# Will this change to a Trainium2 kernel pass its check?

The kernel runs 3 model parts in a row (dcn, ernie, nllbd) on the 8 cores of one Trainium2 chip. It is written with Tile and Bass and kept as a source tree under src/, which a build step joins into one file. The check builds it, runs it in the instruction-level simulator with the race detector on, and compares the outputs with a reference. The source before the change passes.

## The change

~~~diff
--- a/src/ernie/out.py
+++ b/src/ernie/out.py
@@ -1,4 +1,5 @@
 from src.common.matmul import accumulate
+from src.common.order import mark
 from src.common.shapes import BF16, F32, P
 def block(k, ex, b):
     nc, parts, mid, rows = k.nc, k.arena[f"ernie.d_all{b}"], k.arena[f"ernie.mid{b}"], k.arena[f"ernie.y{b}"]
@@ -7,7 +8,8 @@
     yT = k.tmp([P, 8, 2, 16], BF16, "yT")
     for odd in range(2):
         pick = lambda ap: ap.rearrange("p (c t two) -> p c t two", c=8, two=2)[:, :, :, odd]
-        nc.vector.tensor_add(yT[:, :, odd, :], pick(acc[:]), pick(mid[:]))
+        inst = nc.vector.tensor_add(yT[:, :, odd, :], pick(acc[:]), pick(mid[:]))
+    mark(k, f"out{b}", inst)
     yield
     ps = k.arena.bank("tp", [32, 8, P], BF16)
     for c in range(8):
--- a/src/ernie/plan.py
+++ b/src/ernie/plan.py
@@ -2,44 +2,48 @@
 from src.common.shapes import F32, P
 from src.common.stream import Load
 from src.ernie.config import BLOCKS, TOKENS
+START = ("nllbd.memory", "ernie.attn1", "tail1")
+ATTN = ("ernie.attn0", "ernie.attn1", "tail2")
+MIXED = ("ernie.attn0", "tail1", "tail2")
+MID = ("ernie.attn1", "tail2", "tail2")
+FFN = ("ernie.ffn0", "tail2", "tail3")
+OUT = ("ernie.ffn0", "tail3", "tail3")
 COLUMNS = [("ernie_g_a", 8), ("ernie_g_m", 8)]
 ROWS = []
 LOADS = [
-    Load("ernie.w_q", "ernie_w_q", (P, 8, 256), "dcn.cross1", "ernie.ffn0", after="c1"),
-    Load("ernie.w_k", "ernie_w_k", (P, 8, P), "dcn.cross1", "ernie.ffn0", after="c1"),
-    Load("ernie.w_v", "ernie_w_v", (P, 8, P), "dcn.cross1", "ernie.ffn0", after="c1"),
-    Load("ernie.w_o", "ernie_w_o", (P, 2, 1024), "dcn.cross1", "ernie.attn2", after="c1"),
-    Load("ernie.w_gate", "ernie_w_gate", (P, 8, 384), "ernie.attn0", "ernie.ffn2", after="qkv0"),
-    Load("ernie.w_up", "ernie_w_up", (P, 8, 384), "ernie.attn0", "ernie.ffn2", after="qkv0"),
-    Load("ernie.w_down", "ernie_w_down", (P, 3, 1024), "ernie.attn0", "ernie.ffn2", after="qkv0"),
+    Load("ernie.w_q", "ernie_w_q", (P, 8, 256), "dcn.cross1", "tail1", after="c1"),
+    Load("ernie.w_k", "ernie_w_k", (P, 8, P), "dcn.cross1", "tail1", after="c1"),
+    Load("ernie.w_v", "ernie_w_v", (P, 8, P), "dcn.cross1", "tail1", after="c1"),
+    Load("ernie.w_o", "ernie_w_o", (P, 2, 1024), "dcn.cross1", "tail2", after="c1"),
+    Load("ernie.w_gate", "ernie_w_gate", (P, 8, 384), "ernie.attn0", "tail3", after="qkv0"),
+    Load("ernie.w_up", "ernie_w_up", (P, 8, 384), "ernie.attn0", "tail3", after="qkv0"),
+    Load("ernie.w_down", "ernie_w_down", (P, 3, 1024), "ernie.attn0", "tail3", after="qkv0"),
 ]
-LAST = "ernie.out2"
-WOVEN = ("nllbd.memory", "ernie.attn0", "ernie.ffn0")
 BUFFERS = [b for load in LOADS for b in load.buffers()] + [
     Buf("ernie.angles", (P, 2, 6, 64), "start", "dcn.deep2"),
     *(Buf(f"ernie.angles{i}", (P, 6, 64, 2), "dcn.deep2", "dcn.deep2") for i in range(2)),
-    Buf("ernie.cos", (P, TOKENS), "dcn.deep2", "ernie.ffn0"),
-    Buf("ernie.sin", (P, TOKENS), "dcn.deep2", "ernie.ffn0"),
-    Buf("ernie.x", (P, 8, P), "dcn.hand", "ernie.mid2"),
-    Buf("ernie.kT", (P, TOKENS), "ernie.attn0", "ernie.attn2"),
-    Buf("ernie.v", (P, 6, P), "ernie.attn0", "ernie.attn2"),
+    Buf("ernie.cos", (P, TOKENS), "dcn.deep2", "tail1"),
+    Buf("ernie.sin", (P, TOKENS), "dcn.deep2", "tail1"),
+    Buf("ernie.x", (P, 8, P), "dcn.hand", "tail2"),
+    Buf("ernie.kT", (P, TOKENS), "nllbd.memory", "tail2"),
+    Buf("ernie.v", (P, 6, P), "nllbd.memory", "tail2"),
 ]
 for b in range(BLOCKS):
     BUFFERS += [
-        Buf(f"ernie.raw{b}", (P, 4, 256), WOVEN[b], WOVEN[b] if b == 2 else f"ernie.attn{b}"),
-        Buf(f"ernie.q{b}", (P, 2, 256), WOVEN[b], f"ernie.attn{b}"),
-        Buf(f"ernie.mix{b}", (P, 2, 256), f"ernie.attn{b}", f"ernie.attn{b}"),
-        *(Buf(f"ernie.probs{b}{h}", (P, 256 * b + 256), f"ernie.attn{b}", f"ernie.attn{b}") for h in range(2)),
-        *(Buf(f"ernie.probsT{b}{l}", (P, 2 * b + 2, 2, P), f"ernie.attn{b}", f"ernie.attn{b}") for l in range(2)),
-        Buf(f"ernie.in{b}", (P, 256), "dcn.hand", "ernie.ffn0"),
-        Buf(f"ernie.in_all{b}", (P, 8, 256), "dcn.hand", f"ernie.attn{b}"),
-        Buf(f"ernie.o_send{b}", (P, 8, 256), f"ernie.attn{b}", LAST if b else "ernie.ffn0"),
-        Buf(f"ernie.o_all{b}", (P, 8, 256), "dcn.hand", f"ernie.mid{b}"),
-        Buf(f"ernie.mid{b}", (P, 256), f"ernie.mid{b}", f"ernie.out{b}", F32),
-        Buf(f"ernie.h{b}", (P, 256), f"ernie.mid{b}", LAST),
-        Buf(f"ernie.h_all{b}", (P, 8, 256), "dcn.hand", f"ernie.ffn{b}"),
-        Buf(f"ernie.d_send{b}", (P, 8, 256), f"ernie.ffn{b}", LAST),
-        Buf(f"ernie.d_all{b}", (P, 8, 256), "dcn.hand", f"ernie.out{b}"),
-        Buf(f"ernie.y{b}", (32, 1024), f"ernie.out{b}", LAST),
+        Buf(f"ernie.in{b}", (P, 256), "dcn.hand", "ernie.attn1"),
+        Buf(f"ernie.in_all{b}", (P, 8, 256), "dcn.hand", START[b]),
+        Buf(f"ernie.raw{b}", (P, 4, 256), START[b], START[b]),
+        Buf(f"ernie.q{b}", (P, 2, 256), START[b], MIXED[b]),
+        *(Buf(f"ernie.probs{b}{h}", (P, 256 * b + 256), ATTN[b], MIXED[b]) for h in range(2)),
+        *(Buf(f"ernie.probsT{b}{l}", (P, 2 * b + 2, 2, P), ATTN[b], MIXED[b]) for l in range(2)),
+        Buf(f"ernie.mix{b}", (P, 2, 256), ATTN[b], MIXED[b]),
+        Buf(f"ernie.o_send{b}", (P, 8, 256), MIXED[b], FFN[b]),
+        Buf(f"ernie.o_all{b}", (P, 8, 256), "dcn.hand", MID[b]),
+        Buf(f"ernie.mid{b}", (P, 256), MID[b], OUT[b], F32),
+        Buf(f"ernie.h{b}", (P, 256), MID[b], "tail1" if b == 0 else "tail3"),
+        Buf(f"ernie.h_all{b}", (P, 8, 256), "dcn.hand", FFN[b]),
+        Buf(f"ernie.d_send{b}", (P, 8, 256), FFN[b], "tail2" if b == 0 else "tail3"),
+        Buf(f"ernie.d_all{b}", (P, 8, 256), "dcn.hand", OUT[b]),
+        Buf(f"ernie.y{b}", (32, 1024), OUT[b], "tail2" if b == 0 else "tail3"),
     ]
 
--- a/src/main.py
+++ b/src/main.py
@@ -19,7 +19,7 @@
 def tile_stack_dcn_ernie_nllbd_kernel(tc, ins, outs):
     last = ORDER[-1][-1]
     bufs = BUFFERS + consts.buffers(last)
-    bufs += Vectors.buffers("early", "start", "dcn.x", last) + Vectors.buffers("late", "ernie.attn1", "ernie.attn1", last)
+    bufs += Vectors.buffers("early", "start", "dcn.x", last) + Vectors.buffers("late", "ernie.attn1", "ernie.ffn0", last)
     with (
         tc.sbuf_pool(name="arena", bufs=1) as sbuf,
         tc.sbuf_pool(name="work", bufs=2) as work,
--- a/src/nllbd/flow.py
+++ b/src/nllbd/flow.py
@@ -1,18 +1,12 @@
 from src.nllbd import attn_out, cross_attn, ffn, out, self_attn
-def layer(k, ex, at):
-    at("nllbd.self")
+def layer(k, ex):
     yield from self_attn.mix(k, ex)
     yield
-    at("nllbd.self_out")
     yield from attn_out.add(k, ex, "o", "nllbd.mix_all", "nllbd.x", "nllbd.x1")
-    at("nllbd.cross")
     yield from cross_attn.mix(k, ex)
     yield
-    at("nllbd.cross_out")
     yield from attn_out.add(k, ex, "co", "nllbd.cmix_all", "nllbd.x1", "nllbd.x2")
-    at("nllbd.ffn")
     yield from ffn.partial(k, ex)
     yield
-    at("nllbd.out")
     yield from out.output(k, ex)
 
--- a/src/nllbd/plan.py
+++ b/src/nllbd/plan.py
@@ -8,38 +8,38 @@
 EARLY_COLUMNS = [("nllbd_b_ck", 1)]
 EARLY_ROWS = [[("nllbd_b_cv", 0)]]
 LOADS = [
-    Load("nllbd.mem", "nllbd_mem", (P, 3, 1024), "ernie.attn0", "ernie.attn0", after="qkv0"),
-    Load("nllbd.w_ck", "nllbd_w_ck", (P, 8, P), "ernie.attn0", "ernie.attn1", after="qkv0"),
-    Load("nllbd.w_cv", "nllbd_w_cv", (P, 8, P), "ernie.attn0", "ernie.attn1", after="qkv0"),
-    Load("nllbd.w_q", "nllbd_w_q", (P, 8, P), "ernie.attn0", "nllbd.self", after="qkv0"),
-    Load("nllbd.w_k", "nllbd_w_k", (P, 8, P), "ernie.attn0", "nllbd.self", after="qkv0"),
-    Load("nllbd.w_v", "nllbd_w_v", (P, 8, P), "ernie.attn0", "nllbd.self", after="qkv0"),
-    Load("nllbd.w_o", "nllbd_w_o", (P, 8, P), "ernie.attn0", "nllbd.self_out", after="qkv0"),
-    Load("nllbd.w_cq", "nllbd_w_cq", (P, 8, P), "ernie.attn0", "nllbd.cross", after="qkv0"),
-    Load("nllbd.w_co", "nllbd_w_co", (P, 8, P), "ernie.attn0", "nllbd.cross_out", after="qkv0"),
-    Load("nllbd.w_up", "nllbd_w_up", (P, 8, 512), "ernie.ffn0", "nllbd.ffn", after="ffn0"),
-    Load("nllbd.w_down", "nllbd_w_down", (P, 4, 1024), "ernie.ffn0", "nllbd.ffn", after="ffn0"),
+    Load("nllbd.mem", "nllbd_mem", (P, 3, 1024), "ernie.attn0", "ernie.ffn0", after="qkv0"),
+    Load("nllbd.w_ck", "nllbd_w_ck", (P, 8, P), "ernie.attn0", "ernie.ffn0", after="qkv0"),
+    Load("nllbd.w_cv", "nllbd_w_cv", (P, 8, P), "ernie.attn0", "ernie.ffn0", after="qkv0"),
+    Load("nllbd.w_q", "nllbd_w_q", (P, 8, P), "ernie.attn0", "tail2", after="qkv0"),
+    Load("nllbd.w_k", "nllbd_w_k", (P, 8, P), "ernie.attn0", "tail2", after="qkv0"),
+    Load("nllbd.w_v", "nllbd_w_v", (P, 8, P), "ernie.attn0", "tail2", after="qkv0"),
+    Load("nllbd.w_o", "nllbd_w_o", (P, 8, P), "ernie.attn0", "tail2", after="qkv0"),
+    Load("nllbd.w_cq", "nllbd_w_cq", (P, 8, P), "ernie.attn0", "tail3", after="qkv0"),
+    Load("nllbd.w_co", "nllbd_w_co", (P, 8, P), "ernie.attn0", "tail3", after="qkv0"),
+    Load("nllbd.w_up", "nllbd_w_up", (P, 8, 512), "ernie.out0", "tail3", after="out0"),
+    Load("nllbd.w_down", "nllbd_w_down", (P, 4, 1024), "ernie.out0", "tail3", after="out0"),
 ]
 BUFFERS = [b for load in LOADS for b in load.buffers()] + [
-    Buf("nllbd.memT", (P, 8, MEMORY), "nllbd.memory", "ernie.attn1"),
-    Buf("nllbd.kcT", (P, MEMORY), "nllbd.memory", "nllbd.cross"),
-    Buf("nllbd.vc", (P, 3, P), "nllbd.memory", "nllbd.cross"),
-    Buf("nllbd.x", (P, 1024), "dcn.hand", "nllbd.self_out"),
-    Buf("nllbd.q", (P, 2, N), "nllbd.memory", "nllbd.cross"),
-    Buf("nllbd.mix", (P, N), "nllbd.self", "nllbd.self_out"),
-    Buf("nllbd.mix_all", (P, 8, N), "dcn.hand", "nllbd.self_out"),
-    Buf("nllbd.o", (N, P), "nllbd.self_out", "nllbd.self_out"),
-    Buf("nllbd.o_all", (N, 8, P), "dcn.hand", "nllbd.self_out"),
-    Buf("nllbd.x1", (N, 1024), "nllbd.self_out", "nllbd.cross_out", F32),
-    Buf("nllbd.cmix", (P, N), "nllbd.cross", "nllbd.cross_out"),
-    Buf("nllbd.cmix_all", (P, 8, N), "dcn.hand", "nllbd.cross_out"),
-    Buf("nllbd.co", (N, P), "nllbd.cross_out", "nllbd.cross_out"),
-    Buf("nllbd.co_all", (N, 8, P), "dcn.hand", "nllbd.cross_out"),
-    Buf("nllbd.x2", (N, 1024), "nllbd.cross_out", "nllbd.out", F32),
-    Buf("nllbd.part", (N, 8, P), "nllbd.ffn", "nllbd.out"),
-    Buf("nllbd.part_all", (N, 8, P), "dcn.hand", "nllbd.out"),
-    Buf("nllbd.sum", (N, P), "nllbd.out", "nllbd.out", F32),
-    Buf("nllbd.sum_all", (N, 8, P), "dcn.hand", "nllbd.out", F32),
-    Buf("nllbd.y", (N, 1024), "nllbd.out", "nllbd.out"),
+    Buf("nllbd.memT", (P, 8, MEMORY), "ernie.attn1", "ernie.ffn0"),
+    Buf("nllbd.kcT", (P, MEMORY), "ernie.attn1", "tail3"),
+    Buf("nllbd.vc", (P, 3, P), "ernie.attn1", "tail3"),
+    Buf("nllbd.x", (P, 1024), "dcn.hand", "tail2"),
+    Buf("nllbd.q", (P, 2, N), "tail1", "tail3"),
+    Buf("nllbd.mix", (P, N), "tail1", "tail3"),
+    Buf("nllbd.mix_all", (P, 8, N), "dcn.hand", "tail2"),
+    Buf("nllbd.o", (N, P), "tail1", "tail3"),
+    Buf("nllbd.o_all", (N, 8, P), "dcn.hand", "tail2"),
+    Buf("nllbd.x1", (N, 1024), "tail1", "tail3", F32),
+    Buf("nllbd.cmix", (P, N), "tail2", "tail3"),
+    Buf("nllbd.cmix_all", (P, 8, N), "dcn.hand", "tail3"),
+    Buf("nllbd.co", (N, P), "tail2", "tail3"),
+    Buf("nllbd.co_all", (N, 8, P), "dcn.hand", "tail3"),
+    Buf("nllbd.x2", (N, 1024), "tail2", "tail3", F32),
+    Buf("nllbd.part", (N, 8, P), "tail3", "tail3"),
+    Buf("nllbd.part_all", (N, 8, P), "dcn.hand", "tail3"),
+    Buf("nllbd.sum", (N, P), "tail3", "tail3", F32),
+    Buf("nllbd.sum_all", (N, 8, P), "dcn.hand", "tail3", F32),
+    Buf("nllbd.y", (N, 1024), "tail3", "tail3"),
 ]
 
--- a/src/schedule.py
+++ b/src/schedule.py
@@ -11,10 +11,8 @@
 from src.nllbd import flow as nllbd
 from src.nllbd import memory
 ORDER = [
-    ("start", "dcn.x"), ("dcn.deep1",), ("dcn.deep2",), ("dcn.cross1",), ("dcn.out",), ("dcn.hand",), ("nllbd.memory",), ("ernie.attn0",),
-    ("ernie.attn1", "ernie.mid0"), ("ernie.ffn0", "ernie.mid1"),
-    ("ernie.attn2", "ernie.out0", "ernie.ffn1", "ernie.mid2", "ernie.out1", "ernie.ffn2", "ernie.out2", "nllbd.self", "nllbd.self_out",
-     "nllbd.cross", "nllbd.cross_out", "nllbd.ffn", "nllbd.out"),
+    ("start", "dcn.x"), ("dcn.deep1",), ("dcn.deep2",), ("dcn.cross1",), ("dcn.out",), ("dcn.hand",), ("nllbd.memory",),
+    ("ernie.attn0",), ("ernie.attn1",), ("ernie.ffn0", "ernie.out0"), ("tail1",), ("tail2",), ("tail3",),
 ]
 def _start(k):
     k.nc.scalar.preload_act_table_set("natural_log_exp_and_others")
@@ -66,23 +64,23 @@
         )
         _second_block(k, ex, w)
         _third_block(k, ex, w)
-        w.add(n=nllbd.layer(k, ex, at))
-        w.play("am am am aq aq A O")
+        w.add(n=nllbd.layer(k, ex))
+        w.play("A O")
         at("ernie.attn1")
         k.late.load(k.nc.sync)
-        w.play("q Q b m b M x b X b B T")
+        w.play("qq m xX Q mm bb f")
+        at("ernie.ffn0")
+        k.late.turn()
+        w.play("ff F M bbb pP")
+        at("ernie.out0")
         hand.gather(k, ex, 0)
-        k.late.turn()
-        w.play("f")
-        at("ernie.ffn0")
-        w.play("ff r fffF rr R y Y")
+        w.play("B T n rr n rr n R n cc n y n Y c n cc n C gg n")
         hand.gather(k, ex, 1)
-        w.play("pP")
+        w.play("u n u n U n gg n gg n zG n Z")
         hand.gather(k, ex, 2)
-        at("ernie.out0")
-        w.play("cc n g n c n n c n c n gg C n uu U g n g n n g n n G n Z n")
+        w.play("v n vv n v n s vv SV n")
         hand.gather(k, ex, 3)
-        w.play("s S n vv n v n v n vv V n h H N")
+        w.play("hH N")
         w.finish()
 def _second_block(k, ex, w):
     w.add(
~~~

## Review

The change moves lifetimes to coarse phases named tail1 to tail3 and reweaves the play strings. The question for src/schedule.py is what each letter stands for and where each phase begins.

~~~text
$ cat -n src/schedule.py | sed -n '1,80p'
1	from src.common import consts
2	from src.common.exchange import opened
3	from src.common.fibers import Weave, run
4	from src.common.shapes import BF16
5	from src.dcn import cross, deep, hand
6	from src.dcn import out as dcn_out
7	from src.dcn import x as dcn_x
8	from src.ernie import attention, attn_out, ffn, mid, qkv, rope
9	from src.ernie import out as ernie_out
10	from src.ernie.config import BLOCKS
11	from src.nllbd import flow as nllbd
12	from src.nllbd import memory
13	ORDER = [
14	    ("start", "dcn.x"), ("dcn.deep1",), ("dcn.deep2",), ("dcn.cross1",), ("dcn.out",), ("dcn.hand",), ("nllbd.memory",), ("ernie.attn0",),
15	    ("ernie.attn1", "ernie.mid0"), ("ernie.ffn0", "ernie.mid1"),
16	    ("ernie.attn2", "ernie.out0", "ernie.ffn1", "ernie.mid2", "ernie.out1", "ernie.ffn2", "ernie.out2", "nllbd.self", "nllbd.self_out",
17	     "nllbd.cross", "nllbd.cross_out", "nllbd.ffn", "nllbd.out"),
18	]
19	def _start(k):
20	    k.nc.scalar.preload_act_table_set("natural_log_exp_and_others")
21	    k.stream.advance("start")
22	    dcn_x.load_die(k)
23	    k.vec.load(k.nc.scalar)
24	    rope.load(k)
25	    k.stream.advance("dcn.x")
26	    consts.build(k)
27	    dcn_x.load_own(k)
28	def _dcn(k, at):
29	    received = [k.arena[f"dcn.{n}"][:] for n in ("z_all", "part_all0", "part_all1")]
30	    with opened(k, len(received), received, dies_only=True) as ex:
31	        dcn_x.turn_die(k)
32	        k.vec.turn()
33	        cross.first(k, ex)
34	        at("dcn.deep1")
35	        deep.first(k)
36	        dcn_x.turn_own(k)
37	        deep.second(k, ex)
38	        rope.tables(k)
39	        cross.begin(k)
40	        dcn_out.gain(k)
41	        run(cross.second(k))
42	        at("dcn.cross1")
43	        for half in range(2):
44	            deep.reduce(k, half)
45	        return dcn_out.output(k, cross.third(k))
46	def _received(k):
47	    names = ["nllbd.x"] + [f"nllbd.{n}_all" for n in ("mix", "o", "cmix", "co", "part", "sum")]
48	    names += [f"ernie.{n}_all{b}" for n in ("in", "o", "h", "d") for b in range(BLOCKS)]
49	    return [k.arena[n][:] for n in names] + [t[:, :] for t in (*k.y0_all, *k.y1_all)]
50	def _layers(k, at, ss):
51	    k.y0_all = [k.nc.dram_tensor(f"y0_all{j}", [256, 1024], BF16) for j in range(hand.PIECES)]
52	    k.y1_all = [k.nc.dram_tensor(f"y1_all{b}", [256, 1024], BF16) for b in range(BLOCKS)]
53	    at("dcn.hand")
54	    with opened(k, len(_received(k)), _received(k)) as ex:
55	        hand.send(k, ex, ss)
56	        at("nllbd.memory")
57	        run(qkv.block(k, 0))
58	        at("ernie.attn0")
59	        w = Weave(
60	            m=memory.keys_values(k),
61	            a=attention.block(k, 0),
62	            o=attn_out.block(k, ex, 0),
63	            x=mid.block(k, ex, 0),
64	            f=ffn.block(k, ex, 0),
65	            p=ernie_out.block(k, ex, 0),
66	        )
67	        _second_block(k, ex, w)
68	        _third_block(k, ex, w)
69	        w.add(n=nllbd.layer(k, ex, at))
70	        w.play("am am am aq aq A O")
71	        at("ernie.attn1")
72	        k.late.load(k.nc.sync)
73	        w.play("q Q b m b M x b X b B T")
74	        hand.gather(k, ex, 0)
75	        k.late.turn()
76	        w.play("f")
77	        at("ernie.ffn0")
78	        w.play("ff r fffF rr R y Y")
79	        hand.gather(k, ex, 1)
80	        w.play("pP")
~~~

Letters m, a, o, x, f, p and n are defined at lines 60-69; the first 80 lines of src/schedule.py show at calls for ernie.attn1 and ernie.ffn0, and none for tail1 to tail3. The question is what the rest of the file binds to the other letters and how at is defined.

~~~text
$ cat -n src/schedule.py | sed -n '78,145p'
78	        w.play("ff r fffF rr R y Y")
79	        hand.gather(k, ex, 1)
80	        w.play("pP")
81	        hand.gather(k, ex, 2)
82	        at("ernie.out0")
83	        w.play("cc n g n c n n c n c n gg C n uu U g n g n n g n n G n Z n")
84	        hand.gather(k, ex, 3)
85	        w.play("s S n vv n v n v n vv V n h H N")
86	        w.finish()
87	def _second_block(k, ex, w):
88	    w.add(
89	        q=qkv.block(k, 1),
90	        b=attention.block(k, 1),
91	        t=attn_out.block(k, ex, 1),
92	        y=mid.block(k, ex, 1),
93	        g=ffn.block(k, ex, 1),
94	        s=ernie_out.block(k, ex, 1),
95	    )
96	def _third_block(k, ex, w):
97	    w.add(
98	        r=qkv.block(k, 2),
99	        c=attention.block(k, 2),
100	        u=attn_out.block(k, ex, 2),
101	        z=mid.block(k, ex, 2),
102	        v=ffn.block(k, ex, 2),
103	        h=ernie_out.block(k, ex, 2),
104	    )
105	def run_all(k):
106	    at = lambda stage: k.stream.advance(stage)
107	    with k.tc.manual_schedule():
108	        _start(k)
109	        _layers(k, at, _dcn(k, at))
~~~

The diff edits src/main.py line 22, where the third argument of Vectors.buffers for the late vectors goes from ernie.attn1 to ernie.ffn0. The question is how the arena, the pools and the stream are constructed in this file.

~~~text
$ cat -n src/main.py | sed -n '1,80p'
1	from src.common import consts
2	from src.common.arena import ARENA_BYTES, Arena
3	from src.common.kernel import Kernel
4	from src.common.stream import Stream
5	from src.common.vectors import Vectors
6	from src.dcn import config as dcn_config
7	from src.dcn import plan as dcn_plan
8	from src.ernie import config as ernie_config
9	from src.ernie import plan as ernie_plan
10	from src.nllbd import config as nllbd_config
11	from src.nllbd import plan as nllbd_plan
12	from src.schedule import ORDER, run_all
13	def input_shard_spec():
14	    return dcn_config.SHARDS | ernie_config.SHARDS | nllbd_config.SHARDS
15	EARLY_COLUMNS = dcn_plan.COLUMNS + ernie_plan.COLUMNS + nllbd_plan.EARLY_COLUMNS
16	EARLY_ROWS = dcn_plan.ROWS + nllbd_plan.EARLY_ROWS
17	LOADS = dcn_plan.LOADS + ernie_plan.LOADS[:4] + nllbd_plan.LOADS[:3] + ernie_plan.LOADS[4:] + nllbd_plan.LOADS[3:]
18	BUFFERS = dcn_plan.BUFFERS + ernie_plan.BUFFERS + nllbd_plan.BUFFERS
19	def tile_stack_dcn_ernie_nllbd_kernel(tc, ins, outs):
20	    last = ORDER[-1][-1]
21	    bufs = BUFFERS + consts.buffers(last)
22	    bufs += Vectors.buffers("early", "start", "dcn.x", last) + Vectors.buffers("late", "ernie.attn1", "ernie.attn1", last)
23	    with (
24	        tc.sbuf_pool(name="arena", bufs=1) as sbuf,
25	        tc.sbuf_pool(name="work", bufs=2) as work,
26	        tc.psum_pool(name="banks", bufs=1) as psum,
27	    ):
28	        k = Kernel(tc, ins, outs, Arena(sbuf, psum, bufs, ORDER), work)
29	        k.vec = Vectors(k, "early", EARLY_COLUMNS, EARLY_ROWS)
30	        k.late = Vectors(k, "late", nllbd_plan.COLUMNS, nllbd_plan.ROWS)
31	        k.stream = Stream(k, LOADS)
32	        run_all(k)
~~~

src/schedule.py line 106 shows that at only calls k.stream.advance, and src/main.py passes ORDER to Arena. The question is how src/common/arena.py places buffers from their lifetimes, and whether placement ignores the at calls.

~~~text
$ cat -n src/common/arena.py | sed -n '1,71p'
1	from dataclasses import dataclass
2	from src.common.shapes import BANK, BF16, nbytes
3	ARENA_BYTES = 176 * 1024
4	RESTS = (4, 3, 2, 1, 0)
5	RINGS = {
6	    "acc": (0, 1, 2, 3),
7	    "rows": (4, 5, 0, 1),
8	    "score": (0, 1, 2, 3),
9	    "wide": (0, 2),
10	    "dense": (4, 5),
11	    "tp": (6, 7),
12	    "aux": (6, 7),
13	}
14	@dataclass(frozen=True)
15	class Buf:
16	    name: str
17	    shape: tuple
18	    first: str
19	    last: str
20	    dtype: object = BF16
21	    @property
22	    def size(self):
23	        return -(-nbytes(self.shape, self.dtype) // 32) * 32
24	def _slack(placed, lo, hi, first, last):
25	    slack = 99
26	    for o, size, f, l in placed:
27	        if o < hi and lo < o + size:
28	            gap = max(first - l, f - last)
29	            if gap <= 0:
30	                return None
31	            slack = min(slack, gap)
32	    return slack
33	def _place(bufs, at, limit, rest):
34	    placed, out = [], {}
35	    for b in bufs:
36	        first, last = at[b.first], at[b.last]
37	        assert first <= last, b
38	        spots = []
39	        for o in sorted({0} | {o + size for o, size, _, _ in placed}):
40	            slack = _slack(placed, o, o + b.size, first, last)
41	            if slack is not None:
42	                spots.append((o + b.size > limit, -min(slack, rest), o))
43	        out[b.name] = min(spots)[2]
44	        placed.append((out[b.name], b.size, first, last))
45	    return out, max(bufs, key=lambda b: out[b.name] + b.size)
46	def solve(bufs, order, limit=ARENA_BYTES, rounds=60):
47	    at = {s: i for i, stages in enumerate(order) for s in stages}
48	    for rest in RESTS:
49	        todo = sorted(bufs, key=lambda b: (-b.size, at[b.first], b.name))
50	        for _ in range(rounds):
51	            out, top = _place(todo, at, limit, rest)
52	            if out[top.name] + top.size <= limit:
53	                return out
54	            todo.remove(top)
55	            todo.insert(0, top)
56	    raise AssertionError(f"the arena is too small: {top.name} ends at {out[top.name] + top.size}")
57	class Arena:
58	    def __init__(self, sbuf, psum, bufs, order):
59	        self.sbuf, self.psum = sbuf, psum
60	        self.bufs = {b.name: b for b in bufs}
61	        self.offsets = solve(bufs, order)
62	        self.tiles, self.turn = {}, {}
63	    def __getitem__(self, name):
64	        if name not in self.tiles:
65	            b = self.bufs[name]
66	            self.tiles[name] = self.sbuf.tile(list(b.shape), b.dtype, offset=self.offsets[name], name=name.replace(".", "_"))
67	        return self.tiles[name]
68	    def bank(self, ring, shape, dtype):
69	        i = self.turn[ring] = self.turn.get(ring, -1) + 1
70	        starts = RINGS[ring]
71	        return self.psum.tile(list(shape), dtype, offset=starts[i % len(starts)] * BANK, name=f"{ring}{i}")
~~~

src/main.py line 31 builds Stream(k, LOADS). The question is how src/common/stream.py matches a load to a stage and what its after argument waits for, since the change sets after to out0.

~~~text
$ cat -n src/common/stream.py | sed -n '1,45p'
1	from dataclasses import dataclass
2	from src.common.arena import Buf
3	from src.common.order import wait_for
4	RING = 16
5	@dataclass(frozen=True)
6	class Load:
7	    name: str
8	    source: str
9	    shape: tuple
10	    at: str
11	    last: str
12	    parts: int = 1
13	    after: str = ""
14	    first: int = 0
15	    def buffers(self):
16	        p, chunks, width = self.shape
17	        return [Buf(f"{self.name}.{i}", (p, chunks // self.parts, width), self.at, self.last) for i in range(self.parts)]
18	class Weight:
19	    def __init__(self, k, load):
20	        self.tiles = [k.arena[b.name] for b in load.buffers()]
21	        self.step = load.shape[1] // load.parts
22	    def __getitem__(self, at):
23	        rows, c, columns = at
24	        return self.tiles[c // self.step][rows, c % self.step, columns]
25	class Stream:
26	    def __init__(self, k, loads):
27	        self.k, self.loads, self.count = k, {x.name: x for x in loads}, 0
28	        self.ring = [k.tc.alloc_semaphore(f"stream{i}") for i in range(RING)]
29	    def weight(self, name):
30	        return Weight(self.k, self.loads[name])
31	    def advance(self, stage):
32	        for load in self.loads.values():
33	            if load.at == stage:
34	                self._issue(load)
35	    def _issue(self, load):
36	        k = self.k
37	        src = k.ins[load.source].rearrange("(c p) n -> p c n", p=load.shape[0])
38	        step = load.shape[1] // load.parts
39	        for i, buf in enumerate(load.buffers()):
40	            dst, sem = k.arena[buf.name], self.ring[self.count % RING]
41	            self.count += 1
42	            with k.tc.tile_critical(name=f"load_{self.count}", done={(sem, 16): [dst[:]]}) as section:
43	                k.nc.sync.dma_start(out=dst[:], in_=src[:, load.first + step * i : load.first + step * (i + 1), :]).then_inc(sem, 16)
44	            if load.after:
45	                wait_for(k, section, load.after)
~~~

The reweave moves the sends and the waits of three blocks relative to one another. The question is which semaphores src/common/exchange.py uses and whether two exchanges can share one.

~~~text
$ cat -n src/common/exchange.py | sed -n '1,51p'
1	from contextlib import contextmanager
2	import concourse.bass as bass
3	from concourse import mybir
4	from concourse.replica_groups import get_cc_xor_peer_info
5	from src.common.shapes import GROUP
6	GATHER = "R p f -> S p R f"
7	SCATTER = "R p S f -> S p R f"
8	DIE = 4
9	MASKS = (0x000F, 0x00F0, 0x0F00, 0xF000)
10	ARMS = 256
11	LATEST = 4
12	class Exchange:
13	    def __init__(self, k, cc):
14	        self.k, self.cc, self.free, self.reading = k, cc, list(cc.sems), []
15	    def _semaphores(self):
16	        self.settle(LATEST)
17	        return self.free.pop(0), self.free.pop(0)
18	    def settle(self, keep=0):
19	        while len(self.reading) > keep:
20	            sem, inc, src = self.reading.pop(0)
21	            self.cc.wait_inc(sem, inc, acquire_for_writing=[src], block_collective=True)
22	    def _send(self, dst, src, **how):
23	        sem, read = self._semaphores()
24	        inc = self.cc.remote_dma_broadcast_einops(dst, src, remote_sem=sem, local_sem=read, **how)
25	        self.reading.append((read, self.k.nc.gpsimd.remote_dma_broadcast_local_sem_inc, src))
26	        self.cc.wait_inc(sem, inc, acquire=[dst])
27	    def gather(self, dst, src, pattern=GATHER, **sizes):
28	        self._send(dst, src, repeat=pattern, **({"sizes": sizes} if sizes else {}))
29	    def scatter(self, dst, src, pattern=SCATTER, **sizes):
30	        self._send(dst, src, rearrange=pattern, **({"sizes": sizes} if sizes else {}))
31	    def _to_die(self, dst, part, src):
32	        sem, read = self._semaphores()
33	        for arm in self.k.tc.SwitchCoreId([mybir.EngineType.Pool], n=ARMS):
34	            me, transfers = arm.logical % DIE, []
35	            for mate in range(DIE):
36	                peer = get_cc_xor_peer_info(arm.logical, me ^ mate, node_id_4=arm.node_id_4)
37	                to = bass.Dst(dst[:, me, :], rid=peer.peer_routing_id, pnc=peer.peer_pid, write_sem=sem.sem)
38	                transfers.append(bass.RemoteDMATransfer(dma_engine_mask=MASKS[mate], src=part(mate), dst=to))
39	            self.cc.remote_dma_fused(transfers, local_sem=read)
40	        self.reading.append((read, 16, src[:]))
41	        self.cc.wait_inc(sem, 16, acquire=[dst[:]])
42	    def die_scatter(self, dst, src):
43	        self._to_die(dst, lambda mate: src[:, mate, :], src)
44	    def die_gather(self, dst, src):
45	        self._to_die(dst, lambda mate: src[:], src)
46	@contextmanager
47	def opened(k, transfers, outs, dies_only=False):
48	    with k.tc.collective(replica_groups=GROUP, sems=2 * transfers, shared_outs=outs, alternate_barrier_sems=dies_only) as cc:
49	        ex = Exchange(k, cc)
50	        yield ex
51	        ex.settle()
~~~

Exchange._send keeps up to four unsettled reads, so a send tile is touched again at a later settle. The question is the order of tile lookups, sends and yields in src/ernie/ffn.py.

~~~text
$ grep -rnE 'arena|yield|ex\.|k\.tmp|mark|nc\.|for |def |range' src/ernie/ffn.py
3:from src.common.order import mark
6:def _silu(k, gate):
8:    g, e, out = (k.tmp([P, n], t, name) for t, name in ((F32, f"gate{n}"), (F32, f"exp{n}"), (BF16, f"silu{n}")))
9:    k.last = nc.vector.tensor_scalar(out=g[:], in0=gate, scalar1=LOWEST, scalar2=None, op0=ALU.max)
10:    nc.scalar.activation(e[:], g[:], ACT.Exp, scale=-1.0)
11:    nc.scalar.activation(e[:], e[:], ACT.Ln, bias=1.0)
12:    nc.scalar.activation(e[:], e[:], ACT.Exp, scale=-1.0)
13:    nc.vector.tensor_mul(out[:], g[:], e[:])
15:def block(k, ex, b):
16:    h, send = k.arena[f"ernie.h_all{b}"], k.arena[f"ernie.d_send{b}"]
17:    wg, wu, wd = (k.weight(f"ernie.w_{n}") for n in ("gate", "up", "down"))
18:    hid = [k.tmp([P, 256], BF16, f"hidden{j}") for j in range(3)]
19:    def products(*parts):
20:        acc = k.arena.bank("dense", [P, 2, 8, 32], F32)
21:        for i, (w, j) in enumerate(parts):
22:            accumulate(k, acc[:, i], [(w[:, c, P * j : P * (j + 1)], h[:, :, 32 * c : 32 * (c + 1)]) for c in range(8)])
23:        return acc[:].rearrange("p i s t -> p (i s t)")
25:    mark(k, f"ffn{b}", k.last)
26:    yield
29:    k.nc.vector.tensor_mul(hid[0][:], acc[:, 256:], s01[:, :256])
30:    yield
32:    k.nc.vector.tensor_mul(hid[1][:], acc[:, :256], s01[:, 256:])
33:    k.nc.vector.tensor_mul(hid[2][:], acc[:, 256:], s2[:])
34:    yield
35:    out = send[:].rearrange("p s (m t) -> p m s t", m=8)
36:    for m in range(0, 8, 2):
37:        acc = k.arena.bank("dense", [P, 2, 8, 32], F32)
38:        for j in range(2):
39:            flat = acc[:, j].rearrange("p s t -> p (s t)")
40:            accumulate(k, flat, [(wd[:, i, P * (m + j) : P * (m + j + 1)], hid[i][:]) for i in range(3)])
43:            yield
44:    ex.scatter(k.arena[f"ernie.d_all{b}"][:], send[:])
~~~

The four gather calls stand between the played strings. The question is which tiles, buffers and sends src/dcn/hand.py uses in send and in gather.

~~~text
$ cat -n src/dcn/hand.py | sed -n '1,23p'
1	from src.common.matmul import turn_chunks
2	from src.common.norms import inverse_root
3	from src.common.shapes import ALU, F32, P
4	from src.common.store import store_rows
5	from src.ernie.config import BLOCKS, EPS
6	PIECES = 4
7	def send(k, ex, ss):
8	    nc, y, scale = k.nc, k.arena["dcn.y"], k.tmp([P, 1], F32, "rstd")
9	    inverse_root(k, scale[:], ss[:, :1], 1.0 / 1024, EPS)
10	    hn = k.arena["dcn.normed"]
11	    nc.vector.tensor_scalar(out=hn[:], in0=y[:], scalar1=scale[:], scalar2=None, op0=ALU.mult)
12	    ps = turn_chunks(k, hn, P, 8)
13	    gain = k.vec.column("ernie_g_a").unsqueeze(2).to_broadcast([P, 8, 32])
14	    for b in range(BLOCKS):
15	        at = slice(32 * (b + 1), 32 * (b + 2))
16	        h = k.arena[f"ernie.in{b}"]
17	        nc.vector.tensor_mul(h[:].rearrange("p (c t) -> p c t", c=8), ps[:, :, at], gain)
18	        ex.gather(k.arena[f"ernie.in_all{b}"][:], h[:])
19	    ps = turn_chunks(k, y, P, 8)
20	    nc.scalar.copy(k.arena["ernie.x"][:], ps[:])
21	def gather(k, ex, j):
22	    ex.gather(k.y0_all[j][:, :], k.arena["dcn.y"][32 * j : 32 * (j + 1), :], "R q f -> S (R q) f")
23	    store_rows(k, k.outs[0], k.y0_all[j], j)
~~~

One hazard is the sync queue behind out0. The question is what src/common/order.py makes mark and wait_for do.

~~~text
$ cat -n src/common/order.py | sed -n '1,6p'
1	from concourse import mybir
2	SYNC = mybir.DependencyInfo(mybir.DependencyClass.Sync, mybir.DependencyReason.DATA)
3	def mark(k, name, inst):
4	    k.marks[name] = inst.ins
5	def wait_for(k, section, name):
6	    k.tc.add_manual_dep(section, k.marks[name].name, SYNC, reason=f"after {name}")
~~~

The lifetimes must cover the buffers of dcn too, since dcn.y is read by gather 3 in the tail. The question is which phase names src/dcn/plan.py uses and whether each still exists in ORDER.

~~~text
$ grep -rnE . src/dcn/plan.py
1:from src.common.arena import Buf
2:from src.common.shapes import F32, P
3:from src.common.stream import Load
4:COLUMNS = [("dcn_b_c0", 2), ("dcn_b_d1", 4), ("dcn_b_d2", 8)]
5:ROWS = [[("dcn_b_c1", 0)], [("dcn_b_c2", 0)], [("dcn_b_d3", 0)], [("dcn_b_n", 0)], [("dcn_g_n", 0)]]
6:LOADS = [
7:    Load("dcn.w_c0", "dcn_w_c0", (P, 8, 256), "start", "dcn.deep1"),
8:    Load("dcn.w_d1", "dcn_w_d1", (P, 8, 512), "dcn.x", "dcn.deep1", parts=2),
9:    Load("dcn.w_d2", "dcn_w_d2", (P, 4, 1024), "dcn.x", "dcn.deep2"),
10:    Load("dcn.w_c1", "dcn_w_c1", (P, 8, 1024), "dcn.x", "dcn.cross1", parts=2),
11:    Load("dcn.w_c2", "dcn_w_c2", (P, 8, 1024), "dcn.deep1", "dcn.out", parts=2, after="z"),
12:    Load("dcn.w_d3", "dcn_w_d3", (P, 8, 1024), "dcn.deep1", "dcn.out", parts=2),
13:]
14:BUFFERS = [b for load in LOADS for b in load.buffers()] + [
15:    Buf("dcn.x", (P, 1024), "start", "dcn.out"),
16:    Buf("dcn.xT", (P, 8, P), "start", "dcn.cross1"),
17:    Buf("dcn.z", (P, 4, 256), "dcn.deep1", "dcn.out"),
18:    Buf("dcn.z_all", (P, 4, 256), "start", "dcn.cross1"),
19:    *(Buf(f"dcn.x_die{b}", (P, 1024), "start", "dcn.x") for b in range(4)),
20:    Buf("dcn.xT_die", (P, 8, 512), "dcn.x", "dcn.deep1"),
21:    Buf("dcn.h1T", (P, 4, 512), "dcn.deep1", "dcn.deep2"),
22:    Buf("dcn.part0", (P, 4, 512), "dcn.deep2", "dcn.out"),
23:    Buf("dcn.part1", (P, 4, 512), "dcn.deep2", "dcn.out"),
24:    Buf("dcn.part_all0", (P, 4, 512), "start", "dcn.out"),
25:    Buf("dcn.part_all1", (P, 4, 512), "start", "dcn.out"),
26:    Buf("dcn.h2T", (P, 8, P), "dcn.out", "dcn.out"),
27:    Buf("dcn.x1", (P, 1024), "dcn.cross1", "dcn.cross1", F32),
28:    Buf("dcn.x2", (P, 1024), "dcn.cross1", "dcn.out", F32),
29:    Buf("dcn.x3", (P, 1024), "dcn.out", "dcn.out", F32),
30:    Buf("dcn.gain", (P, 1024), "dcn.cross1", "dcn.out"),
31:    Buf("dcn.x1T", (P, 8, P), "dcn.cross1", "dcn.cross1"),
32:    Buf("dcn.normed", (P, 1024), "dcn.hand", "dcn.hand"),
33:    Buf("dcn.sum", (P, 512), "dcn.out", "dcn.out", F32),
34:    *(Buf(f"dcn.c1{n}", (P, 512), "dcn.cross1", "dcn.cross1", F32) for n in range(2)),
35:    *(Buf(f"dcn.c2{n}", (P, 512), "dcn.out", "dcn.out", F32) for n in range(2)),
36:    *(Buf(f"dcn.x2b{n}", (P, 512), "dcn.cross1", "dcn.cross1") for n in range(2)),
37:    *(Buf(f"dcn.x2T{n}", (P, 4, P), "dcn.cross1", "dcn.cross1") for n in range(2)),
38:    *(Buf(f"dcn.xn{n}", (P, 512), "dcn.out", "dcn.out", F32) for n in range(2)),
39:    Buf("dcn.junk", (P, 512), "dcn.out", "dcn.out"),
40:    Buf("dcn.y", (P, 1024), "dcn.out", "ernie.out0"),
(41 lines in all)
~~~

src/dcn/plan.py line 40 ends dcn.y at ernie.out0: the last phase before the change, index 9 after it, while gather 1 to 3 read dcn.y in the tails. The question is what docs say of tiles placed by offset over another.

~~~text
$ grep -rnE 'offset=|[Rr]elease|deadlock' docs
(library or docs, not printed)
~~~

The grep pointed to docs/trainium-docs/programming-models/02-tile.md lines 48-65 on tile offsets. The question is what Tile does when an older tile is used after a newer tile wrote the shared bytes.

~~~text
$ cat -n docs/trainium-docs/programming-models/02-tile.md | sed -n '46,67p'
(library or docs, not printed)
~~~

The lines showed that the first write of an offset tile waits for the last use of earlier tiles on its bytes. The open question is whether the check stops on that wait.

## Verdict

1. The change reweaves the play strings, splits the last phase into tail1 to tail3 and moves ernie.out0 to index 9, beside ernie.ffn0.
2. src/dcn/plan.py line 40 still ends dcn.y at ernie.out0. Before, that was the last phase of ORDER, so _slack in src/common/arena.py let no later tile share its bytes. Now tiles of tail1, tail2 and tail3 have gaps of 1, 2 and 3 and may lie there.
3. src/dcn/hand.py line 22 reads dcn.y at gathers 1, 2 and 3, inside the tails, and Exchange.settle touches it again up to five sends later. Tile makes the first write of a sharing tile wait for that last use. If a tail tile such as a send buffer is written first and its own send stands ahead of gather 3 on Pool, the waits close a cycle. This risk weighs most. The offsets were not computed; sharing is likely, as many large weights stay live.
4. Mark out0 is set by p before at("ernie.out0"), so the w_up and w_down waits point backwards: closed.
5. The bank rings and work tiles were not worked through and stay open.

Forecast: deadlock.

## The check

~~~text
tile_stack_dcn_ernie_nllbd.py: 45 modules, 1248 lines
E   concourse.bass_interp.DeadlockException: Deadlock detected!
E   Tile ernie_y0_2035 (needed by I-2057, InstTensorCopy from src/ernie/out.py:17) is waiting for a slot of tag 'offset=6656 bytes=2048 bufs=1 align_bytes=32' of pool 'arena' (bufs=1); live tiles on the bytes of that tag's free slots: ernie_in2_1421.
E   Tile dense24_2111 (needed by I-2112, InstMatmult from src/common/matmul.py:5) is waiting for a slot of tag 'offset=8192 bytes=2048 bufs=1 align_bytes=32' of pool 'banks' (bufs=1); all of that tag's slots are held by dense22_2097.
E   If the tiles on a line above must be live at the same time, raise bufs= for their tag or give some of them another tag.
E   If tiles on the same bytes must be live at the same time, give one of them other bytes, for example with offset= or a larger ring window.
Core 0 deadlocked waiting for tile slot ernie_y0_2035 (space=SB, bytes=262144, tag=Some("offset=6656 bytes=2048 bufs=1 align_bytes=32_arena_95")) in I-2057
Core 0 deadlocked waiting for tile slot dense24_2111 (space=PSUM, bytes=262144, tag=Some("offset=8192 bytes=2048 bufs=1 align_bytes=32_banks_101")) in I-2112
(cores stuck: [0]; every core's waits and its program are in check.log)
1 failed
~~~

## Finding the cause

The check stopped in Tile's scheduler: ernie_y0 waits for bytes still held by ernie_in2, a lifetime that the verdict does not name, and not the dcn.y one. The question is which lines of check.log name ernie_in, ernie_y0 or dcn_y.

~~~text
$ grep -rnE 'ernie_in2|ernie_in1|dcn_y|ernie_y0' check.log
5570:Core 0 deadlocked waiting for tile slot ernie_y0_2035 (space=SB, bytes=262144, tag=Some("offset=6656 bytes=2048 bufs=1 align_bytes=32_arena_95")) in instruction I-2057
6572:E   Tile ernie_y0_2035 (needed by I-2057, InstTensorCopy from src/ernie/out.py:17) is waiting for a slot of tag 'offset=6656 bytes=2048 bufs=1 align_bytes=32' of pool 'arena' (bufs=1); live tiles on the bytes of that tag's free slots: ernie_in2_1421.
~~~

The question is where src/ernie/plan.py now sets the in and y buffers.

~~~text
$ grep -rnE '^START|^ATTN|^MIXED|^MID|^FFN|^OUT|ernie\.in|ernie\.y|ernie\.h\{|send' src/ernie/plan.py
5:START = ("nllbd.memory", "ernie.attn1", "tail1")
6:ATTN = ("ernie.attn0", "ernie.attn1", "tail2")
7:MIXED = ("ernie.attn0", "tail1", "tail2")
8:MID = ("ernie.attn1", "tail2", "tail2")
9:FFN = ("ernie.ffn0", "tail2", "tail3")
10:OUT = ("ernie.ffn0", "tail3", "tail3")
33:        Buf(f"ernie.in{b}", (P, 256), "dcn.hand", "ernie.attn1"),
34:        Buf(f"ernie.in_all{b}", (P, 8, 256), "dcn.hand", START[b]),
40:        Buf(f"ernie.o_send{b}", (P, 8, 256), MIXED[b], FFN[b]),
43:        Buf(f"ernie.h{b}", (P, 256), MID[b], "tail1" if b == 0 else "tail3"),
45:        Buf(f"ernie.d_send{b}", (P, 8, 256), FFN[b], "tail2" if b == 0 else "tail3"),
47:        Buf(f"ernie.y{b}", (32, 1024), OUT[b], "tail2" if b == 0 else "tail3"),
~~~

The log lines name ernie_y0 at offset 6656 as the waiting tile and show no dcn_y line; src/ernie/plan.py line 33 ends ernie.in at ernie.attn1. The question is whether the kernel passes once the in tiles keep their bytes through ernie.ffn0.

Tile ernie_y0 waits for the slot of tag offset 6656, on whose bytes live tile ernie_in2 lies. src/dcn/hand.py line 18 sends in0 to in2 as transfers 1 to 3, and before each send Exchange.settle uses the oldest sent tiles again while more than four are pending: O is send 4, X 5, F 6, the nllbd.x gather in P 7 and the y1_all gather 8. So in2 is settled at send 8, in phase ernie.ffn0, after send 7 has read y0. The write of y0 waits for the last use of in2, and that use stands behind send 7 on the transfers' queue, which needs y0. The change set this off by ending ernie.in at ernie.attn1 in src/ernie/plan.py; before, it ended at ernie.ffn0, and out0 lay a phase later.

~~~diff
--- a/src/ernie/plan.py
+++ b/src/ernie/plan.py
@@ -30,7 +30,7 @@
 ]
 for b in range(BLOCKS):
     BUFFERS += [
-        Buf(f"ernie.in{b}", (P, 256), "dcn.hand", "ernie.attn1"),
+        Buf(f"ernie.in{b}", (P, 256), "dcn.hand", "ernie.ffn0"),
         Buf(f"ernie.in_all{b}", (P, 8, 256), "dcn.hand", START[b]),
         Buf(f"ernie.raw{b}", (P, 4, 256), START[b], START[b]),
         Buf(f"ernie.q{b}", (P, 2, 256), START[b], MIXED[b]),
~~~

The arena likely places y0 and d_send0 off the in tiles, so this deadlock should go. A pass is likely but not certain: dcn.y still ends at ernie.out0 while gathers 1 to 3 read it, and a second deadlock on dcn.y would show that some tail tile lies on its bytes.

~~~text
tile_stack_dcn_ernie_nllbd.py: 45 modules, 1248 lines
E   concourse.bass_interp.DeadlockException: Deadlock detected!
E   Tile ernie_raw2_2132 (needed by I-2151, InstTensorCopy from src/ernie/qkv.py:16) is waiting for a slot of tag 'offset=12800 bytes=2048 bufs=1 align_bytes=32' of pool 'arena' (bufs=1); all of that tag's slots are held by dcn_y_1335.
E   If the tiles on a line above must be live at the same time, raise bufs= for their tag or give some of them another tag.
E   If tiles on the same bytes must be live at the same time, give one of them other bytes, for example with offset= or a larger ring window.
Core 0 deadlocked waiting for tile slot ernie_raw2_2132 (space=SB, bytes=262144, tag=Some("offset=12800 bytes=2048 bufs=1 align_bytes=32_arena_95")) in I-2151
(cores stuck: [0]; every core's waits and its program are in check.log)
1 failed
~~~

The first deadlock is gone, so the kernel did not pass but moved on: ernie_raw2 now waits at offset 12800 for dcn_y, the hazard of src/dcn/plan.py line 40. The question is whether ending dcn.y at tail3 lets it pass.

Tile ernie_raw2, first written at src/ernie/qkv.py line 16, waits for the slot at offset 12800 that dcn_y holds. src/dcn/plan.py line 40 ends dcn.y at ernie.out0. The change moved that stage from the last phase of ORDER to index 9 in src/schedule.py, so the arena gave the 2048 bytes to raw2 of tail1, index 10. Yet src/dcn/hand.py line 22 sends rows of dcn.y in gathers 1, 2 and 3. Gathers 1 to 3 come after the letter R in program order. raw2 must wait for their settles.

~~~diff
--- a/src/dcn/plan.py
+++ b/src/dcn/plan.py
@@ -37,6 +37,6 @@
     *(Buf(f"dcn.x2T{n}", (P, 4, P), "dcn.cross1", "dcn.cross1") for n in range(2)),
     *(Buf(f"dcn.xn{n}", (P, 512), "dcn.out", "dcn.out", F32) for n in range(2)),
     Buf("dcn.junk", (P, 512), "dcn.out", "dcn.out"),
-    Buf("dcn.y", (P, 1024), "dcn.out", "ernie.out0"),
+    Buf("dcn.y", (P, 1024), "dcn.out", "tail3"),
 ]
 
~~~

The arena should then keep every tail tile off the bytes of dcn.y through gather 3, so this wait should go. With both lifetimes covering their last settles, the kernel likely passes; the remaining risk is that the arena places other tiles anew and a further short lifetime shows.

~~~text
tile_stack_dcn_ernie_nllbd.py: 45 modules, 1248 lines
Relative error of output 0 in the simulator: 3.261e-03
Relative error of output 1 in the simulator: 4.745e-03
Relative error of output 2 in the simulator: 5.923e-03
1 passed
~~~

The fix was run again with one part left out at a time (lines of the changed kernel):
- src/dcn/plan.py:40: needed; without it: E   concourse.bass_interp.DeadlockException: Deadlock detected!
- src/ernie/plan.py:33: needed; without it: E   concourse.bass_interp.DeadlockException: Deadlock detected!

## Why

Two lifetimes ended too early. src/ernie/plan.py ended ernie.in at ernie.attn1, but Exchange.settle uses in2 again at send 8, in phase ernie.ffn0, behind send 7, which reads y0; y0's write waited for that use. The first check showed ernie_y0 waiting for bytes held by ernie_in2. src/dcn/plan.py ended dcn.y at ernie.out0, which the new ORDER put before tail1, while gathers 1 to 3 send its rows later; the next check showed ernie_raw2 waiting for dcn_y. Leaving out either repair gave a deadlock again; the runs do not isolate the rest of the second cycle.

The first try slipped by repairing only ernie.in, although the verdict had named dcn.y; both were needed.

In these runs the build deadlocked while the lifetime of ernie.in or dcn.y ended in a phase before its last settle, and held where both reached it.

Read before the verdict: src/schedule.py:1-80, src/schedule.py:78-145, src/main.py:1-80, src/common/arena.py:1-71, src/common/stream.py:1-45, src/common/exchange.py:1-51, src/dcn/hand.py:1-23, src/common/order.py:1-6, docs/trainium-docs/programming-models/02-tile.md:46-67.
